# Will this change to a Trainium2 kernel pass its check?

The kernel runs 3 model parts in a row (gemma1b, dsv2, olmo1) on the 8 cores of one Trainium2 chip. It is written with Tile and Bass and kept as a source tree under src/, which a build step joins into one file. The check builds it, runs it in the instruction-level simulator with the race detector on, and compares the outputs with a reference. The source before the change passes.

## The change

~~~diff
--- a/src/common/ffn.py
+++ b/src/common/ffn.py
@@ -1,5 +1,5 @@
 from src.common.consts import ALU
-def lift(nc, s, banks, tiles, depth, gate, up, moving, act_fn, act, hidden, columns, split=0):
+def lift(nc, s, banks, tiles, depth, gate, up, moving, act_fn, act, hidden, columns, split=0, tick=None):
     pe, sc, dve = s.pe, s.act, s.dve
     ring, counts, fulls = 3 if split else len(banks), [], {}
     def products(bank, at, w, m, ks):
@@ -13,6 +13,8 @@
                 last = products(banks[2 * i + 1], 0, up, m, ks)
                 if ks[-1] == depth - 1:
                     fulls[i] = pe.up(last)
+                elif i == 0 and tick:
+                    tick()
     for i, (m, rows) in enumerate(tiles):
         wide = split and i < ring
         bank, second = (banks[2 * i], banks[2 * i + 1]) if wide else (banks[i % ring],) * 2
@@ -48,8 +50,10 @@
         else:
             nc.scalar.wait_ge(pe.sem, full)
             freed.append((sc, sc.up(nc.scalar.copy(out(n), view(bank[:, :columns])))))
-def fold(nc, pe, ident, bank, parts, columns):
+def fold(nc, pe, ident, bank, parts, columns, tick=None):
     for r in range(8):
         last = nc.tensor.matmul(bank[:, :columns], ident[:, :], parts(r), start=r == 0, stop=r == 7)
+        if tick and r == 0:
+            tick()
     return pe.up(last)
 
--- a/src/common/setup.py
+++ b/src/common/setup.py
@@ -34,25 +34,25 @@
         mine = ins["gemma1b_" + name].rearrange("(j c) d -> c j d", c=8)[bass.ds(pid, 1), :, :]
         nc.gpsimd.dma_start(t.own[:48, i, :], mine.rearrange("o j d -> (o j) d"))
     nc.gpsimd.dma_start(c.pos[:, 2:6], t.where[:, bass.ds(pid * 4 + 2, 4)])
+    nc.gpsimd.iota(t.key1[:], [[1, 8], [8, 48]], base=0, channel_multiplier=0)
 def load_query(nc, ins, t, pid):
     for i, name in enumerate(("cos", "sin")):
         tiles = ins["gemma1b_" + name].rearrange("(s k p) d -> s p k d", s=2, p=96)
         nc.sync.dma_start(t.query[:96, i, :, :], tiles[bass.ds(pid % 2, 1), :, :, :].rearrange("o p k d -> (o p) k d"))
 def load_rest(nc, ins, c, t):
-    nc.gpsimd.iota(t.key1[:], [[1, 8], [8, 48]], base=0, channel_multiplier=0)
-    nc.gpsimd.dma_start(t.turns[:], t.tables[:, 128:384])
-    nc.gpsimd.dma_start(c.pos[:, 0:2], t.where[:, 0:2])
+    nc.sync.dma_start(t.turns[:], t.tables[:, 128:384])
+    nc.sync.dma_start(c.pos[:, 0:2], t.where[:, 0:2])
     for name, (first, rows, _, _) in GAINS.items():
         if first >= LATER:
             at = first - LATER
-            nc.gpsimd.dma_start(t.grow2[at : at + rows, :], ins[name].rearrange("(r d) -> r d", d=128))
+            nc.sync.dma_start(t.grow2[at : at + rows, :], ins[name].rearrange("(r d) -> r d", d=128))
     for row, name in ((92, "olmo1_cos"), (93, "olmo1_sin")):
         for at in (0, 64):
-            nc.gpsimd.dma_start(t.grow2[row - LATER : row - LATER + 1, at : at + 64], ins[name][:, :])
+            nc.sync.dma_start(t.grow2[row - LATER : row - LATER + 1, at : at + 64], ins[name][:, :])
     for i, name in enumerate(("cos", "sin")):
         tiles = ins["dsv2_" + name].rearrange("(j q c) d -> c j q d", q=2, c=4)
         for k in range(4):
-            nc.gpsimd.dma_start(t.cs2[32 * k : 32 * k + 32, i, :, :], tiles[k, :, :, :])
+            nc.sync.dma_start(t.cs2[32 * k : 32 * k + 32, i, :, :], tiles[k, :, :, :])
 def gains(nc, dve, c, got, first, last):
     for at, count, added, factor in [*GAINS.values(), (92, 2, 0.0, 1.0)]:
         if first <= at < last:
--- a/src/common/stream.py
+++ b/src/common/stream.py
@@ -4,16 +4,12 @@
         self.tc, self.turn = tc, 0
         self.sems = [tc.alloc_semaphore(f"stream{i}") for i in range(self.DEPTH)]
         self.pace, self.ticks, self.need = tc.alloc_semaphore("pace"), 0, 0
-    def gate(self, lanes, sent):
-        nc = self.tc.nc
-        first = sent[(slice(0, 1),) + (slice(0, 1),) * (len(sent.shape) - 1)]
-        with lanes.section("gate", [sent]) as s:
-            s.pool.up(nc.gpsimd.memset(first, 0.0))
-            nc.gpsimd.nop().then_inc(self.pace, 1)
+    def tick(self):
+        self.tc.nc.tensor.nop().then_inc(self.pace, 1)
         self.ticks += 1
+    def gate(self):
         self.need = self.ticks
-    def batch(self, *loads, queue=None):
-        queue = queue or self.tc.nc.sync
+    def batch(self, *loads):
         sem = self.sems[self.turn % self.DEPTH]
         tensors = list({id(load[0]): load[0] for load in loads}.values())
         with self.tc.tile_critical(name=f"load{self.turn}", done={(sem, 16 * len(loads)): [t[:] for t in tensors]}):
@@ -21,7 +17,7 @@
                 self.tc.nc.sync.wait_ge(self.pace, self.need)
                 self.need = 0
             for tensor, source, *dst in loads:
-                queue.dma_start(dst[0] if dst else tensor[:], source).then_inc(sem, 16)
+                self.tc.nc.sync.dma_start(dst[0] if dst else tensor[:], source).then_inc(sem, 16)
         self.turn += 1
     def run(self, batches):
         for loads in batches:
--- a/src/dsv2/attn_out.py
+++ b/src/dsv2/attn_out.py
@@ -6,7 +6,7 @@
     uses = [m.sums, m.x1, m.sq, m.xg, m.rs, m.h0, m.h1, c.y0t, c.ident, c.ones, c.gain, c.eps, b[6], b[7]]
     with lanes.section("dsv2.attn_out", uses) as s:
         pe, act, dve = s.pe, s.act, s.dve
-        full = ffn.fold(nc, pe, c.ident, b[7], lambda r: m.sums[:, r, :, :], TILES * OWN)
+        full = ffn.fold(nc, pe, c.ident, b[7], lambda r: m.sums[:, r, :, :], TILES * OWN, env.stream.tick)
         y = b[7][:, : TILES * OWN].rearrange("p (n t) -> p n t", n=TILES)
         x = c.y0t[:, :, :OWN]
         nc.vector.wait_ge(pe.sem, full)
--- a/src/dsv2/ffn.py
+++ b/src/dsv2/ffn.py
@@ -7,13 +7,13 @@
         env.nc.gpsimd.memset(t[:, 16 * 684 :], 0.0)
 def prepare_lower(env, m):
     env.nc.gpsimd.memset(m.down[:, 5, :], 0.0)
-def _lift(nc, s, m, banks, tiles, hid, moving, columns, split=0):
+def _lift(nc, s, m, banks, tiles, hid, moving, columns, split=0, tick=None):
     return ffn.lift(
         nc, s, banks, tiles, TILES,
         lambda i, k: m.gate[:, 684 * k + 128 * i : 684 * k + 128 * i + 128],
         lambda i, k: m.up[:, 684 * k + 128 * i : 684 * k + 128 * i + 128],
         moving,
-        ACT.Silu, lambda i: m.act[:, i, :], lambda i: hid[: HIDDEN_ROWS[i], i, :], columns, split,
+        ACT.Silu, lambda i: m.act[:, i, :], lambda i: hid[: HIDDEN_ROWS[i], i, :], columns, split, tick,
     )
 def _lower(nc, s, m, banks, outs, hid, out, ready, columns):
     ffn.lower(
@@ -29,7 +29,7 @@
         clear = s.dve.up(nc.vector.memset(m.hidb[:, 5, :], 0.0))
         nc.vector.wait_ge(s.dve.sem, clear)
         moving = lambda k: (m.ha0, m.ha1)[k // SPLIT][:, k % SPLIT, :]
-        _lift(nc, s, m, b[0:6], TILES_ROWS, m.hida, moving, 8 * FIRST, SPLIT)
+        _lift(nc, s, m, b[0:6], TILES_ROWS, m.hida, moving, 8 * FIRST, SPLIT, env.stream.tick)
         nc.scalar.preload_act_table_set(LOG_EXP)
 def lower(env, m):
     nc, b = env.nc, env.banks
--- a/src/dsv2/fold.py
+++ b/src/dsv2/fold.py
@@ -1,16 +1,16 @@
 from src.common import ffn
 from src.common.consts import ALU
 from src.dsv2.config import FIRST, OWN, SPLIT, TILES
-def _run(env, m, name, sums, tiles, a, z, bank):
+def _run(env, m, name, sums, tiles, a, z, bank, tick=None):
     nc, c = env.nc, env.c
     t, n = z - a, tiles.stop - tiles.start
     with env.lanes.section(name, [sums, m.x1, m.y1t, c.ident, bank]) as s:
-        full = ffn.fold(nc, s.pe, c.ident, bank, lambda r: sums[:, r, :, :], n * t)
+        full = ffn.fold(nc, s.pe, c.ident, bank, lambda r: sums[:, r, :, :], n * t, tick)
         y = bank[:, : n * t].rearrange("p (n t) -> p n t", n=n)
         nc.vector.wait_ge(s.pe.sem, full)
         s.dve.up(nc.vector.tensor_tensor(m.y1t[:, tiles, a:z], y, m.x1[:, tiles, a:z], ALU.add))
 def first(env, m):
-    _run(env, m, "dsv2.fold", m.sumsa, slice(0, TILES), 0, FIRST, env.banks[7])
+    _run(env, m, "dsv2.fold", m.sumsa, slice(0, TILES), 0, FIRST, env.banks[7], env.stream.tick)
 def second(env, m, half):
     tiles = slice(SPLIT * half, SPLIT * half + SPLIT)
     _run(env, m, "dsv2.fold", (m.sumsb0, m.sumsb1)[half], tiles, FIRST, OWN, env.banks[half])
--- a/src/dsv2/queries.py
+++ b/src/dsv2/queries.py
@@ -13,6 +13,8 @@
                     last = nc.tensor.matmul(b[n][:, :256], w, hall[:, :, j, :], start=k == 0, stop=k == TILES - 1)
                 if i:
                     full[n] = pe.up(last)
+                elif n == 2:
+                    env.stream.tick()
         for n in (2, 0, 1):
             nc.scalar.wait_ge(pe.sem, full[n])
             got = act.up(nc.scalar.activation(m.q[:, n, :], b[n][:, :256], ACT.Copy, scale=SCALE))
--- a/src/gemma1b/attn_out.py
+++ b/src/gemma1b/attn_out.py
@@ -10,6 +10,8 @@
             for h in range(HEADS):
                 at = TURN * TILES * i
                 last = nc.tensor.matmul(b[6][:, at : at + TURN * TILES], c.ident[:, :], m.ysums[:, 2 * h + i, :, :], start=h == 0, stop=h == HEADS - 1)
+                if i + h == 0:
+                    env.stream.tick()
         full = pe.up(last)
         y = b[6][:, : OWN * TILES].rearrange("p (s n t) -> p n s t", s=2, n=TILES)
         halves = lambda ap: ap.rearrange("p n (s t) -> p n s t", s=2)
--- a/src/gemma1b/ffn.py
+++ b/src/gemma1b/ffn.py
@@ -4,13 +4,13 @@
 TILES_ROWS = [(i, rows) for i, (_, rows) in enumerate(HIDDEN_TILES)]
 AT = [at for at, _ in HIDDEN_TILES]
 ROWS = [rows for _, rows in HIDDEN_TILES]
-def _lift(nc, s, m, banks, tiles, hid, a, z, split=0):
+def _lift(nc, s, m, banks, tiles, hid, a, z, split=0, tick=None):
     return ffn.lift(
         nc, s, banks, tiles, TILES,
         lambda i, k: m.gate[:, k, AT[i] : AT[i] + ROWS[i]],
         lambda i, k: m.up[:, k, AT[i] : AT[i] + ROWS[i]],
         lambda k: m.hall0[:, :, k, a:z] if k < SPLIT else m.hall1[:, :, k - SPLIT, a:z],
-        ACT.Gelu_apprx_tanh, lambda i: m.act[:, i, :], lambda i: hid[: ROWS[i], i, :], 8 * (z - a), split,
+        ACT.Gelu_apprx_tanh, lambda i: m.act[:, i, :], lambda i: hid[: ROWS[i], i, :], 8 * (z - a), split, tick,
     )
 def _lower(nc, s, m, banks, outs, hid, part, ready, columns):
     ffn.lower(
@@ -22,7 +22,7 @@
 def lift(env, m):
     nc, lanes, b = env.nc, env.lanes, env.banks
     with lanes.section("gemma.lift", [m.hall0, m.hall1, m.gate, m.up, m.act, m.hida, *b[:6]]) as s:
-        _lift(nc, s, m, b[0:6], TILES_ROWS, m.hida, 0, FIRST, SPLIT)
+        _lift(nc, s, m, b[0:6], TILES_ROWS, m.hida, 0, FIRST, SPLIT, env.stream.tick)
         nc.scalar.preload_act_table_set(LOG_EXP)
 def lower(env, m):
     nc, lanes, b = env.nc, env.lanes, env.banks
--- a/src/gemma1b/fold.py
+++ b/src/gemma1b/fold.py
@@ -9,7 +9,7 @@
     uses = [sums, m.fold, m.fsq, m.rs, m.x1, c.y0t, c.ident, c.ones, c.gain, c.eps, b[7], b[6]]
     with lanes.section("gemma.fold", uses) as s:
         pe, act, dve = s.pe, s.act, s.dve
-        full = ffn.fold(nc, pe, c.ident, b[7], lambda r: sums[:, r, :, :], TILES * t)
+        full = ffn.fold(nc, pe, c.ident, b[7], lambda r: sums[:, r, :, :], TILES * t, None if second else env.stream.tick)
         y = b[7][:, : TILES * t].rearrange("p (n t) -> p n t", n=TILES)
         sq, yg = m.fsq[:, :, :t], m.fold[:, :, :t]
         nc.scalar.wait_ge(pe.sem, full)
--- a/src/gemma1b/queries.py
+++ b/src/gemma1b/queries.py
@@ -9,6 +9,8 @@
         for part in range(2):
             for k in range(TILES):
                 last = nc.tensor.matmul(b[5 + part][:, :Q], m.wq[:, k, 128 * part : 128 * part + 128], m.hq[:, :, k, :], start=k == 0, stop=k == TILES - 1)
+                if part + k == 0:
+                    env.stream.tick()
             ready.append(s.pe.up(last))
         lo, hi = b[5][:, :Q], b[6][:, :Q]
         view = lambda ap: ap.rearrange("p (c t) -> p c t", c=8)
--- a/src/schedule.py
+++ b/src/schedule.py
@@ -56,6 +56,7 @@
     setup.load_query(nc, env.ins, t, pid)
     *first, wo = g_layer.attention_loads(env, g)
     stream.run(first)
+    setup.load_rest(nc, env.ins, env.c, t)
     with Round(tc, [g.hq[:], g.kvall[:], g.ysums[:], g.hall0[:], g.hall1[:]]) as r:
         setup.load_own(nc, env.ins, env.c, t, nc.gpsimd.partition_id())
         g_entry.root(env, g)
@@ -65,28 +66,27 @@
         setup.fill_first(nc, env.lanes, env.arena, env.c, t)
         g_keys.run(env, g)
         r.gather(1, g.kvo[:])
-        stream.gate(env.lanes, g.kvo)
-        setup.load_rest(nc, env.ins, env.c, t)
         setup.mask(nc, env.lanes, env.c, t)
         g_queries.run(env, g)
+        stream.gate()
         stream.batch(*wo)
         lifts = g_layer.lift_loads(env, g)
         stream.run([load] for load in lifts[:2])
         g_scores.run(env, g)
         g_mix.run(env, g)
         r.scatter(2, g.yhead[:])
-        stream.gate(env.lanes, g.yhead)
+        g_attn_out.run(env, g)
+        stream.gate()
         more = d_layer.attention_loads(env, d)
         stream.batch(lifts[2])
         stream.batch(more["w_lift"], more["w_o"][0])
-        g_attn_out.run(env, g)
         r.gather(3, g.h20[:])
         r.gather(4, g.h21[:])
-        stream.gate(env.lanes, g.h21)
         setup.fill_rest(nc, env.lanes, env.arena, env.c, t)
 def gemma_ffn(env, g, d):
     stream = env.stream
     g_ffn.lift(env, g)
+    stream.gate()
     stream.run(g_layer.lower_loads(env, g))
     more = d_layer.attention_loads(env, d)
     stream.batch(more["w_kv"])
@@ -99,26 +99,26 @@
     lifts = d_layer.lift_loads(env, d)
     with Round(tc, [g.sumsa[:], d.hall0[:], d.hall1[:], d.latall[:]]) as r:
         r.scatter(0, g.parta[:])
-        stream.gate(env.lanes, g.parta)
-        stream.batch(*lifts[:3])
         d_layer.pack(env, d)
         nc.scalar.preload_act_table_set(GELU)
         g_ffn.lift_piece(env, g, 0, 4)
         nc.scalar.preload_act_table_set(LOG_EXP)
         g_fold.run(env, g, second=False)
+        stream.gate()
+        stream.batch(*lifts[:2])
         d_entry.run(env, d)
         r.gather(1, d.h0[:])
         r.gather(2, d.h1[:])
         d_latent.run(env, d)
         r.gather(3, d.lat[:])
-        stream.gate(env.lanes, d.lat)
         nc.scalar.preload_act_table_set(GELU)
         g_ffn.lift_piece(env, g, 4, 7)
         nc.scalar.preload_act_table_set(LOG_EXP)
         d_queries.run(env, d)
-        stream.batch(*lifts[3:])
+        stream.gate()
+        stream.batch(*lifts[2:])
         keys = o_layer.loads(env, o)["k"]
-        stream.batch(*keys[:2])
+        stream.batch(*keys[:1])
         d_keys.run(env, d)
     d_scores.run(env, d)
     d_mix.run(env, d)
@@ -127,22 +127,20 @@
         r.scatter(0, d.part[:])
         g_ffn.lower_piece(env, g, 0, 9)
         r.scatter(3, g.partb[:])
-        env.stream.gate(env.lanes, g.partb)
+        d_attn_out.run(env, d)
+        env.stream.gate()
         d_ffn.prepare_lower(env, d)
-        env.stream.batch(*d_layer.lower_loads(env, d))
-        d_attn_out.run(env, d)
+        env.stream.batch(d_layer.lower_loads(env, d)[0])
         r.gather(1, d.h0[:])
         r.gather(2, d.h1[:])
-        env.stream.gate(env.lanes, d.h1)
         o_cache.run(env, o, 0)
-        o_cache.run(env, o, 1)
         g_fold.run(env, g, second=True)
 def dsv2_ffn(env, d, o):
     d_ffn.pack(env, d)
     d_ffn.lift(env, d)
-    more = o_layer.loads(env, o)
-    env.stream.batch(*more["k"][2:])
-    env.stream.batch(*more["qkv"])
+    env.stream.gate()
+    env.stream.batch(*d_layer.lower_loads(env, d)[1:])
+    env.stream.batch(*o_layer.loads(env, o)["k"][1:])
     d_ffn.pack_more(env, d)
     d_ffn.lower(env, d)
 def tail(env, g, d, o, outs):
@@ -151,18 +149,20 @@
     into = [d.sumsa[:], o.hall[:], o.mixall[:], d.sumsb0[:], d.sumsb1[:], o.res[:], y0[:], y1[0][:], y1[1][:], y2[:]]
     with Round(tc, into) as r:
         r.scatter(0, d.parta[:])
-        stream.gate(env.lanes, d.parta)
-        more = o_layer.loads(env, o)
-        stream.batch(*more["v"])
-        stream.batch(*more["wo"])
         nc.scalar.preload_act_table_set(SILU)
         d_ffn.lift_piece(env, d, 0, 1)
         nc.scalar.preload_act_table_set(LOG_EXP)
-        o_cache.run(env, o, 2)
+        o_cache.run(env, o, 1)
         d_fold.first(env, d)
+        stream.gate()
+        more = o_layer.loads(env, o)
+        stream.batch(*more["qkv"])
+        stream.batch(*more["v"])
+        stream.batch(*more["wo"])
         o_entry.run(env, o, d.y1t)
         r.gather(1, o.h[:])
         r.scatter(5, d.y1t[:, :, 0:6].rearrange("p (s n) t -> p s n t", s=8))
+        o_cache.run(env, o, 2)
         o_cache.run(env, o, 3)
         g_output.rows(env, g)
         r.to_rank0(6, g.nat[:48, :], g_output.place(y0))
~~~

## Review

The diff rewrites gate and batch in src/common/stream.py: the increment of pace moves from a gpsimd nop in a section to a bare nop on the tensor engine. Which semaphores does batch use, what does the wait on pace sit in, and does anything order the nop?

~~~text
$ cat -n src/common/stream.py | sed -n '1,60p'
1	class Stream:
2	    DEPTH = 8
3	    def __init__(self, tc):
4	        self.tc, self.turn = tc, 0
5	        self.sems = [tc.alloc_semaphore(f"stream{i}") for i in range(self.DEPTH)]
6	        self.pace, self.ticks, self.need = tc.alloc_semaphore("pace"), 0, 0
7	    def gate(self, lanes, sent):
8	        nc = self.tc.nc
9	        first = sent[(slice(0, 1),) + (slice(0, 1),) * (len(sent.shape) - 1)]
10	        with lanes.section("gate", [sent]) as s:
11	            s.pool.up(nc.gpsimd.memset(first, 0.0))
12	            nc.gpsimd.nop().then_inc(self.pace, 1)
13	        self.ticks += 1
14	        self.need = self.ticks
15	    def batch(self, *loads, queue=None):
16	        queue = queue or self.tc.nc.sync
17	        sem = self.sems[self.turn % self.DEPTH]
18	        tensors = list({id(load[0]): load[0] for load in loads}.values())
19	        with self.tc.tile_critical(name=f"load{self.turn}", done={(sem, 16 * len(loads)): [t[:] for t in tensors]}):
20	            if self.need:
21	                self.tc.nc.sync.wait_ge(self.pace, self.need)
22	                self.need = 0
23	            for tensor, source, *dst in loads:
24	                queue.dma_start(dst[0] if dst else tensor[:], source).then_inc(sem, 16)
25	        self.turn += 1
26	    def run(self, batches):
27	        for loads in batches:
28	            self.batch(*loads)
29	def pieces(tensor, source, cuts, dst=None):
30	    dst = tensor[:] if dst is None else dst
31	    edges = [0, *cuts, source.shape[1]]
32	    return [(tensor, source[:, a:z, :], dst[:, a:z, :]) for a, z in zip(edges, edges[1:])]
~~~

Lines 15-25 of stream.py show one of eight semaphores picked by turn, and a wait on pace inside tile_critical on sync; nothing there orders a bare nop. The hunks of src/schedule.py move gates and batches. In what order do batches, gates, rounds and exchanges stand before the change, and where is exchange's Round imported from?

~~~text
$ cat -n src/schedule.py | sed -n '1,80p'
1	import src.dsv2.attn_out as d_attn_out
2	import src.dsv2.entry as d_entry
3	import src.dsv2.ffn as d_ffn
4	import src.dsv2.fold as d_fold
5	import src.dsv2.keys as d_keys
6	import src.dsv2.latent as d_latent
7	import src.dsv2.layer as d_layer
8	import src.dsv2.mix as d_mix
9	import src.dsv2.output as d_output
10	import src.dsv2.plan as d_plan
11	import src.dsv2.queries as d_queries
12	import src.dsv2.scores as d_scores
13	import src.gemma1b.attn_out as g_attn_out
14	import src.gemma1b.entry as g_entry
15	import src.gemma1b.ffn as g_ffn
16	import src.gemma1b.fold as g_fold
17	import src.gemma1b.keys as g_keys
18	import src.gemma1b.layer as g_layer
19	import src.gemma1b.mix as g_mix
20	import src.gemma1b.output as g_output
21	import src.gemma1b.plan as g_plan
22	import src.gemma1b.queries as g_queries
23	import src.gemma1b.scores as g_scores
24	import src.olmo1.cache as o_cache
25	import src.olmo1.entry as o_entry
26	import src.olmo1.layer as o_layer
27	import src.olmo1.mix as o_mix
28	import src.olmo1.output as o_output
29	import src.olmo1.plan as o_plan
30	import src.olmo1.scores as o_scores
31	import src.olmo1.token as o_token
32	from src.common import setup
33	from src.common.consts import GELU, LOG_EXP, SILU
34	from src.common.env import Env
35	from src.common.exchange import Round, on_rank0
36	def run(tc, ins, outs, stack):
37	    nc = tc.nc
38	    env = Env(tc, ins, stack)
39	    g = env.arena.lay("gemma", g_plan.TABLE)
40	    d = env.arena.lay("dsv2", d_plan.TABLE)
41	    o = env.arena.lay("olmo", o_plan.TABLE)
42	    t = setup.place(nc, env.arena)
43	    with tc.manual_schedule():
44	        gemma_attention(env, g, d, t)
45	        gemma_ffn(env, g, d)
46	        dsv2_attention(env, d, g, o)
47	        dsv2_out(env, d, g, o)
48	        dsv2_ffn(env, d, o)
49	        tail(env, g, d, o, outs)
50	def gemma_attention(env, g, d, t):
51	    nc, tc, stream = env.nc, env.tc, env.stream
52	    nc.sync.dma_start(env.c.ident32[:], t.tables[:, 0:128])
53	    setup.load_first(nc, env.ins, env.c, t)
54	    pid = nc.sync.partition_id()
55	    g_entry.load(nc, env.ins, g, pid)
56	    setup.load_query(nc, env.ins, t, pid)
57	    *first, wo = g_layer.attention_loads(env, g)
58	    stream.run(first)
59	    with Round(tc, [g.hq[:], g.kvall[:], g.ysums[:], g.hall0[:], g.hall1[:]]) as r:
60	        setup.load_own(nc, env.ins, env.c, t, nc.gpsimd.partition_id())
61	        g_entry.root(env, g)
62	        setup.fill_norm(nc, env.lanes, env.arena, env.c, t)
63	        g_entry.run(env, g)
64	        r.scatter(0, g.hmine[:])
65	        setup.fill_first(nc, env.lanes, env.arena, env.c, t)
66	        g_keys.run(env, g)
67	        r.gather(1, g.kvo[:])
68	        stream.gate(env.lanes, g.kvo)
69	        setup.load_rest(nc, env.ins, env.c, t)
70	        setup.mask(nc, env.lanes, env.c, t)
71	        g_queries.run(env, g)
72	        stream.batch(*wo)
73	        lifts = g_layer.lift_loads(env, g)
74	        stream.run([load] for load in lifts[:2])
75	        g_scores.run(env, g)
76	        g_mix.run(env, g)
77	        r.scatter(2, g.yhead[:])
78	        stream.gate(env.lanes, g.yhead)
79	        more = d_layer.attention_loads(env, d)
80	        stream.batch(lifts[2])
~~~

The rest of the file holds the remaining moved calls. Which batches and rounds follow in the ffn and tail parts?

~~~text
$ cat -n src/schedule.py | sed -n '81,160p'
81	        stream.batch(more["w_lift"], more["w_o"][0])
82	        g_attn_out.run(env, g)
83	        r.gather(3, g.h20[:])
84	        r.gather(4, g.h21[:])
85	        stream.gate(env.lanes, g.h21)
86	        setup.fill_rest(nc, env.lanes, env.arena, env.c, t)
87	def gemma_ffn(env, g, d):
88	    stream = env.stream
89	    g_ffn.lift(env, g)
90	    stream.run(g_layer.lower_loads(env, g))
91	    more = d_layer.attention_loads(env, d)
92	    stream.batch(more["w_kv"])
93	    stream.batch(more["w_q"])
94	    stream.batch(more["w_o"][1])
95	    d_ffn.prepare(env, d)
96	    g_ffn.lower(env, g)
97	def dsv2_attention(env, d, g, o):
98	    nc, tc, stream = env.nc, env.tc, env.stream
99	    lifts = d_layer.lift_loads(env, d)
100	    with Round(tc, [g.sumsa[:], d.hall0[:], d.hall1[:], d.latall[:]]) as r:
101	        r.scatter(0, g.parta[:])
102	        stream.gate(env.lanes, g.parta)
103	        stream.batch(*lifts[:3])
104	        d_layer.pack(env, d)
105	        nc.scalar.preload_act_table_set(GELU)
106	        g_ffn.lift_piece(env, g, 0, 4)
107	        nc.scalar.preload_act_table_set(LOG_EXP)
108	        g_fold.run(env, g, second=False)
109	        d_entry.run(env, d)
110	        r.gather(1, d.h0[:])
111	        r.gather(2, d.h1[:])
112	        d_latent.run(env, d)
113	        r.gather(3, d.lat[:])
114	        stream.gate(env.lanes, d.lat)
115	        nc.scalar.preload_act_table_set(GELU)
116	        g_ffn.lift_piece(env, g, 4, 7)
117	        nc.scalar.preload_act_table_set(LOG_EXP)
118	        d_queries.run(env, d)
119	        stream.batch(*lifts[3:])
120	        keys = o_layer.loads(env, o)["k"]
121	        stream.batch(*keys[:2])
122	        d_keys.run(env, d)
123	    d_scores.run(env, d)
124	    d_mix.run(env, d)
125	def dsv2_out(env, d, g, o):
126	    with Round(env.tc, [d.sums[:], d.hall20[:], d.hall21[:], g.sumsb[:]]) as r:
127	        r.scatter(0, d.part[:])
128	        g_ffn.lower_piece(env, g, 0, 9)
129	        r.scatter(3, g.partb[:])
130	        env.stream.gate(env.lanes, g.partb)
131	        d_ffn.prepare_lower(env, d)
132	        env.stream.batch(*d_layer.lower_loads(env, d))
133	        d_attn_out.run(env, d)
134	        r.gather(1, d.h0[:])
135	        r.gather(2, d.h1[:])
136	        env.stream.gate(env.lanes, d.h1)
137	        o_cache.run(env, o, 0)
138	        o_cache.run(env, o, 1)
139	        g_fold.run(env, g, second=True)
140	def dsv2_ffn(env, d, o):
141	    d_ffn.pack(env, d)
142	    d_ffn.lift(env, d)
143	    more = o_layer.loads(env, o)
144	    env.stream.batch(*more["k"][2:])
145	    env.stream.batch(*more["qkv"])
146	    d_ffn.pack_more(env, d)
147	    d_ffn.lower(env, d)
148	def tail(env, g, d, o, outs):
149	    nc, tc, stream = env.nc, env.tc, env.stream
150	    y0, y1, y2 = g_output.buffer(env), d_output.buffers(env), o_output.buffer(env)
151	    into = [d.sumsa[:], o.hall[:], o.mixall[:], d.sumsb0[:], d.sumsb1[:], o.res[:], y0[:], y1[0][:], y1[1][:], y2[:]]
152	    with Round(tc, into) as r:
153	        r.scatter(0, d.parta[:])
154	        stream.gate(env.lanes, d.parta)
155	        more = o_layer.loads(env, o)
156	        stream.batch(*more["v"])
157	        stream.batch(*more["wo"])
158	        nc.scalar.preload_act_table_set(SILU)
159	        d_ffn.lift_piece(env, d, 0, 1)
160	        nc.scalar.preload_act_table_set(LOG_EXP)
~~~

Schedule lines 50-160 showed the order: load_rest followed the gate on g.kvo, and batches followed gates. Open hazards include bytes of t.turns, t.grow2, t.cs2 and t.key1 written earlier; a sync wait on pace standing ahead of other sync work; and reuse of a stream semaphore. Where does setup place its tiles?

~~~text
$ cat -n src/common/setup.py | sed -n '1,80p'
1	import numpy as np
2	from concourse import bass, mybir
3	from src.common.arena import BF16, F32, WEIGHT, half
4	from src.common.consts import ALU, FAR, GAINS, LATER, LOG_EXP, ROWS
5	from src.common import tables
6	I32 = mybir.dt.int32
7	AT = WEIGHT + 138496
8	TEMPS = {
9	    "grow": (AT, [128, 128], BF16),
10	    "grow0": (AT + 11520, [128, 128], BF16),
11	    "key1": (AT + 256, [128, 8, 48], I32),
12	    "late": (AT + 8448, [128, 2, 384], F32),
13	    "own": (AT + 3328, [128, 2, 128], BF16),
14	    "query": (AT + 7424, [128, 2, 2, 128], BF16),
15	    "turns": (AT + 3840, [128, 256], F32),
16	    "grow2": (AT + 4864, [128, 128], BF16),
17	    "key2": (AT + 5120, [128, 8, 32], I32),
18	    "cs2": (AT + 6144, [128, 2, 2, 32], BF16),
19	    "cs2r": (AT + 6400, [128, 2, 2, 4, 32], BF16),
20	}
21	def place(nc, arena):
22	    t = arena.lay("setup", TEMPS)
23	    t.tables = nc.inline_tensor(np.concatenate([tables.identity(), tables.quarter_turn(32), tables.quarter_turn(64)], axis=1), "tables32")
24	    t.where = nc.inline_tensor(tables.positions(), "positions32")
25	    return t
26	def load_first(nc, ins, c, t):
27	    nc.scalar.preload_act_table_set(LOG_EXP)
28	    nc.scalar.dma_start(t.grow0[:9, :], ins["gemma1b_g_a"].rearrange("(r d) -> r d", d=128))
29	    for name, (first, rows, _, _) in GAINS.items():
30	        if 0 < first < LATER:
31	            nc.scalar.dma_start(t.grow[first - 9 : first - 9 + rows, :], ins[name].rearrange("(r d) -> r d", d=128))
32	def load_own(nc, ins, c, t, pid):
33	    for i, name in enumerate(("cos", "sin")):
34	        mine = ins["gemma1b_" + name].rearrange("(j c) d -> c j d", c=8)[bass.ds(pid, 1), :, :]
35	        nc.gpsimd.dma_start(t.own[:48, i, :], mine.rearrange("o j d -> (o j) d"))
36	    nc.gpsimd.dma_start(c.pos[:, 2:6], t.where[:, bass.ds(pid * 4 + 2, 4)])
37	def load_query(nc, ins, t, pid):
38	    for i, name in enumerate(("cos", "sin")):
39	        tiles = ins["gemma1b_" + name].rearrange("(s k p) d -> s p k d", s=2, p=96)
40	        nc.sync.dma_start(t.query[:96, i, :, :], tiles[bass.ds(pid % 2, 1), :, :, :].rearrange("o p k d -> (o p) k d"))
41	def load_rest(nc, ins, c, t):
42	    nc.gpsimd.iota(t.key1[:], [[1, 8], [8, 48]], base=0, channel_multiplier=0)
43	    nc.gpsimd.dma_start(t.turns[:], t.tables[:, 128:384])
44	    nc.gpsimd.dma_start(c.pos[:, 0:2], t.where[:, 0:2])
45	    for name, (first, rows, _, _) in GAINS.items():
46	        if first >= LATER:
47	            at = first - LATER
48	            nc.gpsimd.dma_start(t.grow2[at : at + rows, :], ins[name].rearrange("(r d) -> r d", d=128))
49	    for row, name in ((92, "olmo1_cos"), (93, "olmo1_sin")):
50	        for at in (0, 64):
51	            nc.gpsimd.dma_start(t.grow2[row - LATER : row - LATER + 1, at : at + 64], ins[name][:, :])
52	    for i, name in enumerate(("cos", "sin")):
53	        tiles = ins["dsv2_" + name].rearrange("(j q c) d -> c j q d", q=2, c=4)
54	        for k in range(4):
55	            nc.gpsimd.dma_start(t.cs2[32 * k : 32 * k + 32, i, :, :], tiles[k, :, :, :])
56	def gains(nc, dve, c, got, first, last):
57	    for at, count, added, factor in [*GAINS.values(), (92, 2, 0.0, 1.0)]:
58	        if first <= at < last:
59	            dve.up(nc.vector.tensor_scalar(c.gain[:, at : at + count], got[:, at - first : at - first + count], added, factor, ALU.add, ALU.mult))
60	def fill_norm(nc, lanes, arena, c, t):
61	    bank = arena.banks[1]
62	    with lanes.section("setup.norm", [c.ident, c.gain, t.grow0, bank]) as s:
63	        rows = s.pe.up(nc.tensor.transpose(half(bank)[:, 0:9], t.grow0[:9, :], c.ident[:9, :9]))
64	        nc.vector.wait_ge(s.pe.sem, rows)
65	        gains(nc, s.dve, c, half(bank), 0, 9)
66	def fill_first(nc, lanes, arena, c, t):
67	    b = arena.banks
68	    uses = [c.ident, c.gain, c.cos1, c.sin1, c.cosq, c.sinq, t.grow, t.own, t.query, b[0], b[2]]
69	    with lanes.section("setup", uses) as s:
70	        pe, act, dve = s.pe, s.act, s.dve
71	        count = LATER - 9
72	        rows = pe.up(nc.tensor.transpose(half(b[0])[:, 0:count], t.grow[:count, :], c.ident[:count, :count]))
73	        for i in range(2):
74	            last = nc.tensor.transpose(half(b[2])[:, 64 * i : 64 * i + 48], t.own[:48, i, :], c.ident[:48, :48])
75	            for k in range(2):
76	                at = 128 + 192 * i + 96 * k
77	                last = nc.tensor.transpose(half(b[2])[:, at : at + 96], t.query[:96, i, k, :], c.ident[:96, :96])
78	        own = pe.up(last)
79	        nc.scalar.wait_ge(pe.sem, own)
80	        nc.scalar.copy(c.cos1[:], half(b[2])[:, 0:48])
~~~

The hunks of src/schedule.py place scatter and gather of Round around the gates, with Round imported from src/common/exchange.py at line 35. This listing shows class heads, some function heads, the head of one table and uses of sync. Where are Round, Arena and section defined?

~~~text
$ grep -rnE '^class |^    def |^TABLE|Round\(|def lay|def place|def section|def swap|sync\.' src/common
src/common/arena.py:5:class Arena:
src/common/arena.py:6:    def __init__(self, nc, stack):
src/common/arena.py:12:    def lay(self, prefix, table):
src/common/stream.py:1:class Stream:
src/common/stream.py:3:    def __init__(self, tc):
src/common/stream.py:7:    def gate(self, lanes, sent):
src/common/stream.py:15:    def batch(self, *loads, queue=None):
src/common/stream.py:21:                self.tc.nc.sync.wait_ge(self.pace, self.need)
src/common/stream.py:26:    def run(self, batches):
src/common/order.py:2:class Line:
src/common/order.py:3:    def __init__(self, sem):
src/common/order.py:5:    def up(self, ins):
src/common/order.py:9:class Section:
src/common/order.py:10:    def __init__(self, tc, name, sems, uses):
src/common/order.py:14:    def __enter__(self):
src/common/order.py:19:    def free(self, line, count, *tensors):
src/common/order.py:22:    def __exit__(self, *exc):
src/common/order.py:29:class Lanes:
src/common/order.py:31:    def __init__(self, tc):
src/common/order.py:34:    def section(self, name, uses):
src/common/setup.py:21:def place(nc, arena):
src/common/setup.py:40:        nc.sync.dma_start(t.query[:96, i, :, :], tiles[bass.ds(pid % 2, 1), :, :, :].rearrange("o p k d -> (o p) k d"))
src/common/consts.py:14:TABLE = {
src/common/env.py:5:class Env:
src/common/env.py:6:    def __init__(self, tc, ins, stack):
src/common/ffn.py:5:    def products(bank, at, w, m, ks):
src/common/exchange.py:4:class Round:
src/common/exchange.py:5:    def __init__(self, tc, into):
src/common/exchange.py:7:    def __enter__(self):
src/common/exchange.py:11:    def __exit__(self, *exc):
src/common/exchange.py:13:    def _send(self, i, mine, **how):
src/common/exchange.py:16:    def gather(self, i, mine, pattern="R p n t -> S p R n t"):
src/common/exchange.py:18:    def scatter(self, i, mine, pattern="R p S n t -> S p R n t"):
src/common/exchange.py:20:    def to_rank0(self, i, mine, place):
src/common/exchange.py:22:        tc.nc.sync.dma_start(place(0), mine)
~~~

Setup lines 7-19 put grow, key1, own, turns, grow2, key2, cs2, cs2r, query, late and grow0 at or above WEIGHT+138496; those lines do not show what else lies there. The grep listed Round in src/common/exchange.py lines 4-22. What waits does Round make?

~~~text
$ cat -n src/common/exchange.py | sed -n '1,40p'
1	from concourse import mybir
2	from concourse.libnrt import get_dma_mask_from_physical, logical_to_physical_core_id, PhysicalAddress
3	CHIP = [list(range(8))]
4	class Round:
5	    def __init__(self, tc, into):
6	        self.tc, self.into = tc, into
7	    def __enter__(self):
8	        self.ctx = self.tc.collective(replica_groups=CHIP, shared_outs=self.into, sems=len(self.into))
9	        self.cc = self.ctx.__enter__()
10	        return self
11	    def __exit__(self, *exc):
12	        return self.ctx.__exit__(*exc)
13	    def _send(self, i, mine, **how):
14	        count = self.cc.remote_dma_broadcast_einops(self.into[i], mine, remote_sem=self.cc.sems[i], **how)
15	        self.cc.wait_inc(self.cc.sems[i], count, acquire=[self.into[i]])
16	    def gather(self, i, mine, pattern="R p n t -> S p R n t"):
17	        self._send(i, mine, repeat=pattern)
18	    def scatter(self, i, mine, pattern="R p S n t -> S p R n t"):
19	        self._send(i, mine, rearrange=pattern)
20	    def to_rank0(self, i, mine, place):
21	        tc, cc, every = self.tc, self.cc, self.into[i]
22	        tc.nc.sync.dma_start(place(0), mine)
23	        for arm in tc.SwitchCoreId(engines=[mybir.EngineType.Pool], n=128):
24	            rank = arm.logical % 8
25	            if rank:
26	                pid, rid, mask = _route(arm, 0)
27	                cc.remote_dma(place(rank), mine, remote_sem=cc.sems[i], pid=pid, routing_id=rid, dma_engine_mask=mask)
28	            else:
29	                phys = [logical_to_physical_core_id(arm.logical + r, arm.node_id_4) for r in range(8)]
30	                total = sum(get_dma_mask_from_physical(p, phys[0]).bit_count() for p in phys[1:])
31	                cc.wait_inc(cc.sems[i], total, acquire=[every])
32	def _route(arm, rank):
33	    phys = logical_to_physical_core_id(arm.logical - arm.logical % 8 + rank, arm.node_id_4)
34	    to = PhysicalAddress.from_phys(phys, node_id=arm.node_id_4)
35	    return to.pnc, to.rid, get_dma_mask_from_physical(int(arm) % 128, phys)
36	def on_rank0(tc, body):
37	    for arm in tc.SwitchCoreId(engines=[mybir.EngineType.SP], n=128):
38	        if arm.logical % 8 == 0:
39	            body()
~~~

Setup lines 7-19 gave the byte offsets of the temporaries but not their neighbours, and schedule lines 39-41 lay three plan tables in the same arena. This grep lists offset rows of the gemma plan, 40 of 52 lines. Which tiles of g_plan overlap WEIGHT+138496 and the bytes of the moved loads?

~~~text
$ grep -rnE '^ *"[a-z0-9_]+": \(|^ *\*\*|^[A-Z_, 0-9]+ = |^TABLE|^for |^    TABLE' src/gemma1b/plan.py
2:TABLE = {
3:    "wk": (W, [128, 9, 256], BF16),
4:    "wv": (W + 4608, [128, 9, 256], BF16),
5:    "wq": (W + 9216, [128, 9, 256], BF16),
6:    "wo": (W + 13824, [128, 2, 1152], BF16),
7:    "gate": (W + 22080, [128, 9, 864], BF16),
8:    "up": (W + 37632, [128, 9, 864], BF16),
9:    "down": (W + 53184, [128, 7, 1152], BF16),
10:    "xo": (A, [128, 1152], BF16),
11:    "xt": (A + 2304, [128, 9, 48], F32),
12:    "sq": (A + 4032, [128, 9, 48], BF16),
13:    "xg": (A + 4896, [128, 9, 48], F32),
14:    "rs": (A + 49600, [128, 48], F32),
15:    "kprod": (A + 6624, [128, 4, 48], F32),
16:    "ksq": (A + 7392, [128, 2, 48], BF16),
17:    "krs": (A + 7584, [128, 48], F32),
18:    "kvo": (A + 7776, [128, 4, 48], BF16),
19:    "kvall": (A + 8160, [128, 8, 4, 48], BF16),
20:    "hmine": (A + 11232, [128, 8, 9, 24], BF16),
21:    "hq": (A + 39712, [128, 8, 9, 24], BF16),
22:    "vt": (A + 47008, [128, 2, 384], BF16),
23:    "v": (A + 43168, [128, 3, 256], BF16),
24:    "qprod": (A + 15168, [128, 4, 192], F32),
25:    "qsq": (A + 18240, [128, 2, 192], BF16),
26:    "qrs": (A + 19008, [128, 192], F32),
27:    "qt": (A + 19776, [128, 2, 192], BF16),
28:    "sm": (A + 20544, [128, 2, 384], F32),
29:    "p": (A + 23616, [128, 2, 384], BF16),
30:    "inv": (A + 25152, [128, 192], F32),
31:    "qraw": (A + 25920, [128, 2, 192], F32),
32:    "kraw": (A + 27456, [128, 2, 48], F32),
33:    "pt": (A + 28224, [128, 3, 192], BF16),
34:    "st": (A + 29376, [128, 16], F32),
35:    "mix": (A + 29440, [128, 2, 192], BF16),
36:    "yhead": (A + 15168, [128, 8, 9, 24], BF16),
37:    "ysums": (A + 49792, [128, 8, 9, 24], BF16),
38:    "t": (A + 30208, [128, 9, 48], F32),
39:    "h20": (A + 31936, [128, 5, 48], BF16),
40:    "h21": (A + 32416, [128, 4, 48], BF16),
41:    "x1": (A + 45280, [128, 9, 48], F32),
(52 lines in all)
~~~

The offsets of the later loads count too: the change moves lifts, lower_loads and the olmo batches against each other in src/schedule.py. This grep opens the olmo plan, named by schedule line 29. At which bytes do the key, qkv, value and wo tiles lie?

~~~text
$ grep -rnE . src/olmo1/plan.py
1:from src.common.arena import BF16, F32, WEIGHT as W, WORK as A
2:TABLE = {
3:    **{f"k{i}": (W + 71232 + 6144 * i, [128, 24, 128], BF16) for i in range(4)},
4:    "v": (W + 46656, [128, 96, 128], BF16),
5:    "wq": (W + 95808, [128, 16, 256], BF16),
6:    "wk": (W + 104000, [128, 16, 256], BF16),
7:    "wv": (W + 138496, [128, 16, 256], BF16),
8:    "wo0": (W + 112192, [128, 8, 256], BF16),
9:    "wo1": (W + 146688, [128, 8, 256], BF16),
10:    "mean": (A + 11520, [128, 6], F32),
11:    "cen": (A + 11552, [128, 16, 6], F32),
12:    "cg": (A + 11936, [128, 16, 6], F32),
13:    "sq": (A + 12320, [128, 16, 6], BF16),
14:    "rs": (A + 12512, [128, 8], F32),
15:    "h": (A + 12544, [128, 16, 6], BF16),
16:    "hall": (A + 13280, [128, 8, 16, 6], BF16),
17:    "qk": (A + 14816, [128, 192], BF16),
18:    "turned": (A + 15200, [128, 192], F32),
19:    "qr": (A + 15968, [128, 192], BF16),
20:    "vt": (A + 16352, [128, 96], F32),
21:    "prod": (A + 16736, [128, 96], F32),
22:    "s": (A + 17120, [128, 96], F32),
23:    "st": (A + 17504, [128, 16], F32),
24:    "p": (A + 17568, [128, 128], BF16),
25:    "inv": (A + 17824, [128, 96], F32),
26:    "pt": (A + 18336, [128, 96], BF16),
27:    "new": (A + 18528, [128, 128], F32),
28:    "t": (A + 19040, [128, 96], F32),
29:    "mix": (A + 19424, [128, 2, 48], BF16),
30:    "mixall": (A + 52256, [128, 8, 2, 48], BF16),
31:    "res": (A + 30400, [128, 8, 2, 6], BF16),
32:    "resp": (A + 30592, [128, 2, 48], BF16),
33:    "x": (A + 30784, [128, 256], BF16),
34:    "y": (A + 31296, [128, 256], BF16),
35:}
~~~

Olmo plan lines 3-9 put k1 at W+77376 to W+83520 and wq at W+95808; exchange line 8 declares the round's outputs on entry. The change reads k1 inside the tail's round, whose outputs include y0, y1 and y2 (schedule line 151). Where do the dsv2 weights lie, and does anyone else pass queue= to batch?

~~~text
$ grep -rnE 'queue=|gate\(env\.lanes, [oy]|lay\(|WEIGHT \+|^(WEIGHT|WORK)|"(w_|gate|up|down)|\*\*\{|buffer' src
src/olmo1/output.py:23:def buffer(env):
src/olmo1/layer.py:5:    k, wo = cache("k_past"), rows("w_o")
src/olmo1/layer.py:8:        "qkv": [(m.wq, rows("w_q")), (m.wk, rows("w_k")), (m.wv, rows("w_v"))],
src/olmo1/plan.py:3:    **{f"k{i}": (W + 71232 + 6144 * i, [128, 24, 128], BF16) for i in range(4)},
src/gemma1b/output.py:8:def buffer(env):
src/gemma1b/layer.py:6:    return [[(w, rows(env, name))] for w, name in ((m.wk, "w_k"), (m.wv, "w_v"), (m.wq, "w_q"), (m.wo, "w_o"))]
src/gemma1b/layer.py:8:    return [(m.gate, rows(env, "w_gate")), *pieces(m.up, rows(env, "w_up"), (6,))]
src/gemma1b/plan.py:7:    "gate": (W + 22080, [128, 9, 864], BF16),
src/gemma1b/plan.py:8:    "up": (W + 37632, [128, 9, 864], BF16),
src/gemma1b/plan.py:9:    "down": (W + 53184, [128, 7, 1152], BF16),
src/schedule.py:39:    g = env.arena.lay("gemma", g_plan.TABLE)
src/schedule.py:40:    d = env.arena.lay("dsv2", d_plan.TABLE)
src/schedule.py:41:    o = env.arena.lay("olmo", o_plan.TABLE)
src/schedule.py:81:        stream.batch(more["w_lift"], more["w_o"][0])
src/schedule.py:92:    stream.batch(more["w_kv"])
src/schedule.py:93:    stream.batch(more["w_q"])
src/schedule.py:94:    stream.batch(more["w_o"][1])
src/schedule.py:150:    y0, y1, y2 = g_output.buffer(env), d_output.buffers(env), o_output.buffer(env)
src/common/arena.py:12:    def lay(self, prefix, table):
src/common/stream.py:10:        with lanes.section("gate", [sent]) as s:
src/common/stream.py:15:    def batch(self, *loads, queue=None):
src/common/setup.py:7:AT = WEIGHT + 138496
src/common/setup.py:22:    t = arena.lay("setup", TEMPS)
src/common/env.py:11:        self.c = self.arena.lay("const", consts.TABLE)
src/dsv2/output.py:9:def buffers(env):
src/dsv2/layer.py:5:    loads = {name: (w, rows(env, name)) for w, name in ((m.wkv, "w_kv"), (m.wq, "w_q"), (m.lift, "w_lift"))}
src/dsv2/layer.py:6:    loads["w_o"] = pieces(m.wo, rows(env, "w_o"), (1,))
src/dsv2/layer.py:17:    return [*pieces(m.gate, rows(env, "w_gate"), (4, 8, 12), body(m.gate)), (m.up, rows(env, "w_up"), body(m.up))]
src/dsv2/plan.py:8:    "gate": (W + 116416, [128, 11040], BF16),
src/dsv2/plan.py:9:    "up": (W, [128, 11040], BF16),
src/dsv2/plan.py:10:    "down": (W + 22080, [128, 6, 2048], BF16),
~~~

The grep put dsv2 gate at W+116416, up at W and down at W+22080, and only the definition of batch names queue= in these lines; the buffers' places were not shown. Which memory do buffer and buffers (gemma1b, dsv2 and olmo1 output.py) take, where does WORK start, and does c.pos match its positions table in type for a sync DMA?

~~~text
$ grep -rnE '"pos"|def positions|int32|sbuf|alloc_|WORK\b.*=|dram|def buffers?\(|^    return (env|nc|\[|tuple|arena|tc|HBM)|place_at|astype' src
src/olmo1/output.py:23:def buffer(env):
src/olmo1/output.py:24:    return env.nc.dram_tensor("y2_all", [SEQS, 2048], BF16)
src/gemma1b/output.py:8:def buffer(env):
src/gemma1b/output.py:9:    return env.nc.dram_tensor("y0_all", [8 * OWN, WIDTH], BF16)
src/gemma1b/layer.py:4:    return env.ins["gemma1b_" + name].rearrange("(k p) n -> p k n", p=128)
src/gemma1b/layer.py:6:    return [[(w, rows(env, name))] for w, name in ((m.wk, "w_k"), (m.wv, "w_v"), (m.wq, "w_q"), (m.wo, "w_o"))]
src/gemma1b/layer.py:8:    return [(m.gate, rows(env, "w_gate")), *pieces(m.up, rows(env, "w_up"), (6,))]
src/gemma1b/layer.py:14:    return [[(m.down, body, m.down[:, :full, :]), (m.down, down[128 * full :, :], m.down[:tail, full, :])]]
src/common/arena.py:4:CONST, WORK, WEIGHT, END = 0, 7936, 62016, 212800
src/common/arena.py:8:        self.base = -(-nc.sbuf_base // 64) * 64
src/common/arena.py:9:        self.slab = stack.enter_context(nc.sbuf_tensor("arena", [128, END // 4], F32, align_bytes=64))
src/common/arena.py:10:        assert nc.sbuf_base - self.base >= END, (nc.sbuf_base, self.base)
src/common/arena.py:19:            out[name] = self.nc.alloc_sbuf_tensor_at(f"{prefix}_{name}", shape, dtype, offset=self.base + at)
src/common/stream.py:5:        self.sems = [tc.alloc_semaphore(f"stream{i}") for i in range(self.DEPTH)]
src/common/stream.py:6:        self.pace, self.ticks, self.need = tc.alloc_semaphore("pace"), 0, 0
src/common/stream.py:32:    return [(tensor, source[:, a:z, :], dst[:, a:z, :]) for a, z in zip(edges, edges[1:])]
src/common/tables.py:12:def positions():
src/common/tables.py:19:    return np.stack(cols, axis=1).astype(np.float32)
src/common/order.py:33:        self.sets = [{e: tc.alloc_semaphore(f"lane_{e}{i}") for e in ENGINES} for i in range(self.RING)]
src/common/setup.py:6:I32 = mybir.dt.int32
src/common/consts.py:25:    "pos": (CONST + 5504, [128, 6], F32),
src/common/norms.py:3:    return nc.scalar.activation(out, src, ACT.Square)
src/dsv2/output.py:9:def buffers(env):
src/dsv2/output.py:10:    return [env.nc.dram_tensor(f"y1_all{half}", [8 * OWN, HALF], BF16) for half in range(2)]
src/dsv2/layer.py:3:    return env.ins["dsv2_" + name].rearrange("(k p) n -> p k n", p=128)
src/dsv2/layer.py:17:    return [*pieces(m.gate, rows(env, "w_gate"), (4, 8, 12), body(m.gate)), (m.up, rows(env, "w_up"), body(m.up))]
src/dsv2/layer.py:21:    return [*pieces(m.down, body, (2,), m.down[:, :5, :]), (m.down, down[640:, :], m.down[:44, 5, :])]
~~~

The buffers are dram tensors and arena.py line 4 starts WEIGHT after WORK, so no output buffer shares k1; positions are float32 and c.pos is F32. Order.py line 33, printed there, makes a ring of lane semaphores, and the removed gate sections shift its turns. What do Section and Lanes wait for when a set is reused?

~~~text
$ cat -n src/common/order.py | sed -n '1,50p'
1	ENGINES = ("pe", "act", "dve", "pool")
2	class Line:
3	    def __init__(self, sem):
4	        self.sem, self.n = sem, 0
5	    def up(self, ins):
6	        ins.then_inc(self.sem, 1)
7	        self.n += 1
8	        return self.n
9	class Section:
10	    def __init__(self, tc, name, sems, uses):
11	        self.tc, self.name, self.uses, self.done = tc, name, list(uses), {}
12	        self.lines = {e: Line(sems[e]) for e in ENGINES}
13	        self.early = set()
14	    def __enter__(self):
15	        self.pe, self.act, self.dve, self.pool = (self.lines[e] for e in ENGINES)
16	        self.ctx = self.tc.tile_critical(name=self.name, done=self.done)
17	        self.ctx.__enter__()
18	        return self
19	    def free(self, line, count, *tensors):
20	        self.done.setdefault((line.sem, count), []).extend(t[:] for t in tensors)
21	        self.early |= {id(t) for t in tensors}
22	    def __exit__(self, *exc):
23	        if exc[0] is None:
24	            last = [t[:] for t in self.uses if id(t) not in self.early]
25	            for line in self.lines.values():
26	                if line.n:
27	                    self.done.setdefault((line.sem, line.n), []).extend(last)
28	        return self.ctx.__exit__(*exc)
29	class Lanes:
30	    RING = 4
31	    def __init__(self, tc):
32	        self.tc, self.turn = tc, 0
33	        self.sets = [{e: tc.alloc_semaphore(f"lane_{e}{i}") for e in ENGINES} for i in range(self.RING)]
34	    def section(self, name, uses):
35	        sems = self.sets[self.turn % self.RING]
36	        self.turn += 1
37	        return Section(self.tc, name, sems, uses)
~~~

Order.py lines 12 and 35 restart every section's counts at zero over four sets of semaphores, and those lines show no wait for reuse; stream.py line 19 likewise restarts at 16 per load. With gate sections gone and one batch more, reuse partners change. What do the pages say that tile_critical with done does with a reused semaphore's count and with waits?

~~~text
$ grep -rnE 'done=|done`|tile_critical.*(sem|wait|clear|reuse)|(clear|reset|reuse|zero).*(critical|semaphore)|semaphore.*(clear|reset|reuse|zero)' docs
(library or docs, not printed)
~~~

The Tile page (02-tile.md, line 147) answered reuse: counts in done start at the section's entry, so sections may share a semaphore, and line 149 leaves ordering shared with Tile. Those lines did not show the code behind it. The body of o_cache was not read and stays open, weighed as small. Does the changed kernel pass?

## Verdict

1. The change moves the pace increment from a gpsimd nop after a memset (stream.py 10-12) to a tensor-engine nop, moves load_rest to sync, splits or delays batches and moves o_cache runs.
2. Blocking: in the diff each tick's call precedes its gate and the waiting batch in traced order. For example, d_attn_out precedes the gate and lower_loads[0], and d_ffn.lift precedes lower_loads[1:]. No such wait precedes its tick, so no cycle was found.
3. Bytes: setup.py 8-19 gives disjoint temporaries; turns, grow2 and cs2 lie above WEIGHT+138496, past gemma's down, which ends at W+69312 (53184 plus 7*1152*2). WORK ends before WEIGHT (arena.py 4). The output buffers are DRAM tensors, so k1 (W+77376) does not meet them in the tail.
4. Types: c.pos and positions are both float32, so that sync DMA needs no cast. The types of the other moved inputs were not printed and likely match.
5. Counts: eight stream semaphores and four lane sets shift partners. Values in done count from entry (02-tile.md 147). Pace remains absolute, with increments from tick alone in the diff.
6. Weighing most: o_cache.run(1) and run(2) now run later, and cache.py was not read. Open, but the old tail already ran pieces 2 and 3 near there, so a failure is unlikely. The gemma-to-dsv2 weight overlaps are only loaded later or at the same point. Likely passes.

Forecast: passes.

## The check

~~~text
tile_stack_gemma1b_dsv2_olmo1.py: 49 modules, 1637 lines
Relative error of output 0 in the simulator: 5.003e-03
Relative error of output 1 in the simulator: 6.582e-03
Relative error of output 2 in the simulator: 7.496e-03
1 passed
~~~

## What the pass rests on

The check passed, with relative errors of 5.003e-03 to 7.496e-03, so the tick, which precedes each gate in traced order, is a candidate for what safety rests on. The diff changed gate and tick in src/common/stream.py. How do tick, gate and the wait in batch read now, and which line sets the count waited for?

~~~text
$ cat -n src/common/stream.py | sed -n '1,24p'
1	class Stream:
2	    DEPTH = 8
3	    def __init__(self, tc):
4	        self.tc, self.turn = tc, 0
5	        self.sems = [tc.alloc_semaphore(f"stream{i}") for i in range(self.DEPTH)]
6	        self.pace, self.ticks, self.need = tc.alloc_semaphore("pace"), 0, 0
7	    def tick(self):
8	        self.tc.nc.tensor.nop().then_inc(self.pace, 1)
9	        self.ticks += 1
10	    def gate(self):
11	        self.need = self.ticks
12	    def batch(self, *loads):
13	        sem = self.sems[self.turn % self.DEPTH]
14	        tensors = list({id(load[0]): load[0] for load in loads}.values())
15	        with self.tc.tile_critical(name=f"load{self.turn}", done={(sem, 16 * len(loads)): [t[:] for t in tensors]}):
16	            if self.need:
17	                self.tc.nc.sync.wait_ge(self.pace, self.need)
18	                self.need = 0
19	            for tensor, source, *dst in loads:
20	                self.tc.nc.sync.dma_start(dst[0] if dst else tensor[:], source).then_inc(sem, 16)
21	        self.turn += 1
22	    def run(self, batches):
23	        for loads in batches:
24	            self.batch(*loads)
~~~

The diff puts the first gate before the batch of wo, and gemma1b/plan.py line 6 names that tile. A wait that needs a later tick would hang if work before that tick reads wo. Which lines in gemma1b read m.wo, and which call env.stream.tick?

~~~text
$ grep -rnE 'm\.wo\b|stream\.tick|m\.yhead|m\.ysums' src/gemma1b
src/gemma1b/mix.py:6:    with env.lanes.section("gemma.mix", [m.v, m.pt, m.inv, m.mix, m.wo, m.yhead, env.c.ones, *b]) as s:
src/gemma1b/mix.py:19:            lambda n, k: m.wo[:, k, 128 * n : 128 * n + 128],
src/gemma1b/mix.py:21:            lambda n: m.yhead[:, :, n, :], Q, lambda bank: bank.rearrange("p (c t) -> p c t", c=8),
src/gemma1b/queries.py:13:                    env.stream.tick()
src/gemma1b/layer.py:6:    return [[(w, rows(env, name))] for w, name in ((m.wk, "w_k"), (m.wv, "w_v"), (m.wq, "w_q"), (m.wo, "w_o"))]
src/gemma1b/fold.py:12:        full = ffn.fold(nc, pe, c.ident, b[7], lambda r: sums[:, r, :, :], TILES * t, None if second else env.stream.tick)
src/gemma1b/ffn.py:25:        _lift(nc, s, m, b[0:6], TILES_ROWS, m.hida, 0, FIRST, SPLIT, env.stream.tick)
src/gemma1b/attn_out.py:6:    uses = [m.ysums, c.ident, m.sq, m.xg, m.rs, m.t, m.xt, m.x1, m.h20, m.h21, c.ones, c.gain, c.eps, b[6], b[7], b[5]]
src/gemma1b/attn_out.py:12:                last = nc.tensor.matmul(b[6][:, at : at + TURN * TILES], c.ident[:, :], m.ysums[:, 2 * h + i, :, :], start=h == 0, stop=h == HEADS - 1)
src/gemma1b/attn_out.py:14:                    env.stream.tick()
~~~

Stream.py lines 7-11 set need to the ticks already traced, and line 17 waits for that count. Mix.py lines 6 and 19 show gemma.mix reading m.wo, and attn_out.py line 14 calls the tick after schedule's g_mix. Raising need by one makes each gated load wait for one tick more than those already traced. Does the kernel then hang, and where is this noticed?

The count in gate makes a load wait for a tick traced before it. Without that, the wo load waits on sync for pace 2. The second tick is in gemma attn_out, which follows the scatter of yhead; yhead comes from gemma.mix, and gemma.mix multiplies by m.wo. The load then waits for its own reader's successor. The kernel should deadlock in the run, with sync waiting for pace; the build likely does not see the cycle.

~~~diff
--- a/src/common/stream.py
+++ b/src/common/stream.py
@@ -8,7 +8,7 @@
         self.tc.nc.tensor.nop().then_inc(self.pace, 1)
         self.ticks += 1
     def gate(self):
-        self.need = self.ticks
+        self.need = self.ticks + 1
     def batch(self, *loads):
         sem = self.sems[self.turn % self.DEPTH]
         tensors = list({id(load[0]): load[0] for load in loads}.values())
~~~

The run should deadlock on the 8 cores: sync likely waits for semaphore pace at src/common/stream.py line 17 in load 3, the batch of wo, while other engines likely wait for that load; no output should be compared.

~~~text
tile_stack_gemma1b_dsv2_olmo1.py: 49 modules, 1637 lines
E   concourse.bass_interp.DeadlockException: Deadlock detected!
Core 3 deadlocked waiting for Sem125 (pace), sem=1 is_ge 2 in I-540
Core 3 deadlocked waiting for Sem101 (lane_pe0), sem=9 is_ge 18 in I-7977
Core 3 deadlocked waiting for Sem101 (lane_pe0), sem=9 is_ge 10 in I-619
Core 3 deadlocked waiting for Sem120 (stream3), sem=0 is_ge 16 in I-615
Core 3 deadlocked waiting for Sem101 (lane_pe0), sem=9 is_ge 11 in I-623
(cores stuck: [0, 1, 2, 3, 4, 5, 6, 7]; every core's waits and its program are in check.log)
1 failed
~~~

## Why

In src/common/stream.py, gate sets need to the number of ticks already traced, and the next batch makes sync wait on pace for that number. For the wo load this is the tick in gemma queries, traced ahead of gemma.mix, the reader of wo, so the wait needs nothing that wo feeds. With need raised by one, the run deadlocked on all eight cores: on core 3, pace stood at 1 against 2 and stream3, the semaphore of the wo load, at 0 against 16. The second tick is in gemma attn_out, traced after gemma.mix. The runs do not isolate whether the pass needs these waits, nor why the other moves are safe. In these runs, gated loads that waited for ticks already traced held, and one that waited for a tick traced after its own reader hung.

Read before the verdict: src/common/stream.py:1-60, src/schedule.py:1-80, src/schedule.py:81-160, src/common/setup.py:1-80, src/common/exchange.py:1-40, src/common/order.py:1-50.
